# Will this change to a Trainium2 kernel pass its check?

The kernel runs 3 model parts in a row (tinystar, lstm, stablelm) on the 8 cores of one Trainium2 chip. It is written with Tile and Bass and kept as a source tree under src/, which a build step joins into one file. The check builds it, runs it in the instruction-level simulator with the race detector on, and compares the outputs with a reference. The source before the change passes.

## The change

~~~diff
--- a/src/lstm/plan.py
+++ b/src/lstm/plan.py
@@ -12,13 +12,13 @@
         Region("l.c0raw", 128 * 2, "begin", "begin"),
         Region("l.cell", c.SEQS * 4, "begin", "end"),
         Region("l.xown", 2 * c.X_BLOCKS * c.CHUNK * 2, "hand", "hand"),
-        Region("l.x0", x, "t1.up", "early"),
-        Region("l.x1", x, "t1.up", "values"),
-        Region("l.trail", c.KB * c.ROWS * 2, "t1.up", "end"),
+        Region("l.x0", x, "t1.up0", "early"),
+        Region("l.x1", x, "t1.up0", "values"),
+        Region("l.trail", c.KB * c.ROWS * 2, "t1.up0", "end"),
         Region("l.slice", 2 * c.SLOTS * c.CHUNK * 2, "hand", "end"),
         Region("l.mine", 128 * 2, "hand", "early"),
         Region("l.part", 5 * 128 * 2, "values", "end"),
-        Region("l.wos", c.KB * 128 * 2, "t1.down2", "end"),
+        Region("l.wos", c.KB * 128 * 2, "t1.down5", "end"),
         Region("l.bos", 128 * 2, "begin", "end"),
     ]
 
--- a/src/schedule.py
+++ b/src/schedule.py
@@ -15,7 +15,10 @@
 from src.stablelm.layer import StableLm
 from src.tinystar import plan as tinystar_plan
 from src.tinystar.layer import TinyStar
-STAGES = ["begin", "t0.att", "t0.up", "t0.down", "t1.att", "t1.up", "t1.down", "t1.down2", "hand", "early", "qkv", "scores", "values", "end"]
+STAGES = ["begin"]
+for _l in range(2):
+    STAGES += [f"t{_l}.att"] + [f"t{_l}.{_part}{_i}" for _part in ("up", "down") for _i in range(6)]
+STAGES += ["hand", "early", "qkv", "scores", "values", "end"]
 STATE = 7.5
 def regions():
     return consts.regions() + tinystar_plan.regions() + lstm_plan.regions() + stablelm_plan.regions()
@@ -51,10 +54,9 @@
     stream.issue(stable.keys.loads("t1.att"))
     tiny.attend(1)
     env.exchange.open(lstm.shared() + stable.shared() + homes, 16)
-    stream.issue(stable.keys.loads("t1.up"))
-    tiny.mlp(1, meanwhile=lambda: stable.keys.turn(15))
-    stream.issue(stable.keys.loads("t1.down"))
-    stream.issue(stable.keys.loads("t1.down2"))
+    tiny.mlp(1, meanwhile=lambda: stable.keys.turn(12))
+    stream.issue(stable.keys.loads("t1.down0"))
+    stream.issue(stable.w.qkv_loads())
     stream.issue(lstm.weight_slice())
 def steps(env, tiny, lstm, stable, y0, y1, outs):
     nc, rows = env.nc, tiny.result()
@@ -114,10 +116,9 @@
         stable.open()
         env.stream.hold(there)
         env.stream.issue(lstm.x_slice())
-        env.stream.issue(stable.w.qkv_loads())
         env.stream.trickle()
         env.stream.issue(stable.value_loads("hand"))
-        stable.keys.turn(8)
+        stable.keys.turn(10)
         weave.add(0, recurrence())
         weave.run()
         env.stream.pump(1e9)
--- a/src/stablelm/config.py
+++ b/src/stablelm/config.py
@@ -9,6 +9,7 @@
 RES = 4
 PIECES = 16
 PER = SEQS // PIECES
-KEYS_BY = (("t1.att", 6), ("t1.up", 8), ("t1.down", 12), ("t1.down2", 16))
+KEYS_BY = (("t1.att", 6), ("t1.up1", 9), ("t1.up3", 12), ("t1.up5", 15), ("t1.down0", 16))
 VALUES_BY = (("hand", 3), ("scores", 12), ("values", 16))
+WEIGHTS_FROM = ("t1.down1", "t1.down2", "t1.down3", "t1.down4")
 
--- a/src/stablelm/plan.py
+++ b/src/stablelm/plan.py
@@ -8,7 +8,7 @@
         Region("s.stack", 128 * 2, "begin", "begin"),
         Region("s.cols", 32 * 4, "begin", "qkv"),
         Region("s.turn", 2 * c.TURN * 4, "begin", "qkv"),
-        Region("s.x", c.HALF * 2, "t1.up", "end"),
+        Region("s.x", c.HALF * 2, "t1.up0", "end"),
         Region("s.hat", c.HALF * 2, "qkv", "qkv"),
         Region("s.h", c.KB * c.SEQS * 2, "qkv", "qkv"),
         Region("s.qk", 2 * c.SHARD * 4, "qkv", "qkv"),
@@ -26,11 +26,11 @@
         Region("s.half", c.HEADS * c.SEQS * 4, "values", "values"),
         Region("s.odd", c.HEADS * c.SEQS * 4, "values", "values"),
         Region("s.mix", 2 * c.SEQS * 2, "values", "values"),
-        Region("s.all", 16 * c.SEQS * 2, "t1.up", "end"),
-        Region("s.ys", 8 * c.SHARD * 2, "t1.up", "end"),
+        Region("s.all", 16 * c.SEQS * 2, "t1.up0", "end"),
+        Region("s.ys", 8 * c.SHARD * 2, "t1.up0", "end"),
         Region("s.res", c.SHARD * 2, "qkv", "end"),
     ]
-    out += [Region(f"s.wqkv{q}", c.KB // 4 * 3 * c.SHARD * 2, "t1.down", "qkv") for q in range(4)]
+    out += [Region(f"s.wqkv{q}", c.KB // 4 * 3 * c.SHARD * 2, c.WEIGHTS_FROM[q], "qkv") for q in range(4)]
     since = lambda table, i: next(stage for stage, n in table if i < n)
     out += [Region(f"s.k{i}", piece, since(c.KEYS_BY, max(i - 1, 0)), "scores") for i in range(c.PIECES + 1)]
     out += [Region(f"s.v{i}", piece, since(c.VALUES_BY, i), "values") for i in range(c.PIECES)]
--- a/src/tinystar/config.py
+++ b/src/tinystar/config.py
@@ -9,6 +9,7 @@
 HB = HIDDEN // P
 PIECES = 6
 DOWN_BLOCKS = HB // PIECES
+UP_COLS = DOWN_BLOCKS * P
 GROUP = 4
 GROUPS = HEADS // GROUP
 MASK_ROW, PEAK_ROW = 64, 96
--- a/src/tinystar/load.py
+++ b/src/tinystar/load.py
@@ -56,9 +56,9 @@
         yield self.o, [(self.o[:], blocks(w("w_o")), 3)]
     def up_loads(self):
         for i in range(c.PIECES):
-            t = self.env.arena.tile(f"t.wup{self.l}.{i}", [P, c.HIDDEN], BF16)
+            t = self.env.arena.tile(f"t.wup{self.l}.{i}", [P, c.KB, c.UP_COLS], BF16)
             self.up.append(t)
-            yield t, [(t[:], self.source("w_up")[i * P : (i + 1) * P, :], 2)]
+            yield t, [(t[:], blocks(self.source("w_up")[:, i * c.UP_COLS : (i + 1) * c.UP_COLS]), 2)]
     def down_loads(self):
         n = c.DOWN_BLOCKS * P
         for i in range(len(self.down), c.PIECES):
--- a/src/tinystar/mlp.py
+++ b/src/tinystar/mlp.py
@@ -3,12 +3,11 @@
 from src.tinystar import config as c
 BANKS = (2, 3, 4, 5)
 SUMS = ((0, slice(0, 512)), (1, slice(512, c.WIDTH)))
-EARLY = c.PIECES // 2
 class Mlp:
     def __init__(self, env):
         self.env = env
         self.ring = Ring(env, "up")
-        self.half, self.sums, self.added = (env.tc.alloc_semaphore(f"mlp_{n}") for n in ("half", "sums", "added"))
+        self.piece, self.sums, self.added = (env.tc.alloc_semaphore(f"mlp_{n}") for n in ("piece", "sums", "added"))
     def run(self, w, h, hid, x):
         env, nc = self.env, self.env.nc
         banks = [env.arena.bank(b, [P, P], F32, "up") for b in BANKS]
@@ -16,11 +15,13 @@
         with Section(env) as section:
             self.ring.open(section, banks, c.HB)
             self.up(w, h, hid)
-            section.finished(self.ring.full, c.HB, [h, *w.up])
+            for i in range(c.PIECES):
+                section.finished(self.ring.full, (i + 1) * c.DOWN_BLOCKS, [w.up[i]])
+                section.finished(self.piece, i + 1, [w.down[i]])
+            section.finished(self.ring.full, c.HB, [h])
             section.finished(self.ring.free, c.HB, [*banks, *env.biases.cols[1:]])
             self.down(w, hid, accs)
-            section.finished(self.half, 1, w.down[:EARLY])
-            section.finished(self.sums, 2, [hid, *w.down[EARLY:], env.biases.rows, env.consts.ones])
+            section.finished(self.sums, 2, [hid, env.biases.rows, env.consts.ones])
             for n, (acc, cols) in enumerate(accs):
                 nc.vector.wait_ge(self.sums, n + 1)
                 nc.vector.tensor_add(x[:, cols], x[:, cols], acc[:]).then_inc(self.added, 1)
@@ -28,9 +29,9 @@
     def up(self, w, h, hid):
         nc, bias = self.env.nc, self.env.biases.col("b_up", w.l)
         for n in range(c.HB):
-            acc = self.ring.fill(n)
+            acc, at = self.ring.fill(n), n % c.DOWN_BLOCKS * P
             for k in range(c.KB):
-                last = nc.tensor.matmul(acc[:], lhsT=w.up[k][:, n * P : (n + 1) * P], rhs=h[:, k, :], start=k == 0, stop=k == c.KB - 1)
+                last = nc.tensor.matmul(acc[:], lhsT=w.up[n // c.DOWN_BLOCKS][:, k, at : at + P], rhs=h[:, k, :], start=k == 0, stop=k == c.KB - 1)
             self.ring.filled(last)
             self.ring.take(nc.scalar, n)
             self.ring.taken(nc.scalar.activation(hid[:, n, :], acc[:], ACT.Gelu_apprx_tanh, bias=bias[:, n : n + 1]))
@@ -38,19 +39,13 @@
         nc, (row, ones) = self.env.nc, self.env.biases.row("b_down", w.l)
         for acc, cols in accs:
             nc.tensor.matmul(acc[:], lhsT=ones, rhs=row[:, cols], start=True, stop=False)
-        middle = EARLY * c.DOWN_BLOCKS
-        order = [(b, half) for b in range(middle) for half in range(2)]
-        order += [(b, half) for half in range(2) for b in range(middle, c.HB)]
-        seen = 0
-        for b, half in order:
-            acc, cols = accs[half]
-            if b >= seen:
-                self.ring.wait_taken(nc.tensor, b)
-                seen = b + 1
-            rhs = w.down[b // c.DOWN_BLOCKS][:, b % c.DOWN_BLOCKS, cols]
-            mm = nc.tensor.matmul(acc[:], lhsT=hid[:, b, :], rhs=rhs, start=False, stop=b == c.HB - 1)
-            if (b, half) == (middle - 1, 1):
-                mm.then_inc(self.half, 1)
-            if b == c.HB - 1:
-                mm.then_inc(self.sums, 1)
+        for b in range(c.HB):
+            piece, at = w.down[b // c.DOWN_BLOCKS], b % c.DOWN_BLOCKS
+            self.ring.wait_taken(nc.tensor, b)
+            for acc, cols in accs:
+                mm = nc.tensor.matmul(acc[:], lhsT=hid[:, b, :], rhs=piece[:, at, cols], start=False, stop=b == c.HB - 1)
+                if b == c.HB - 1:
+                    mm.then_inc(self.sums, 1)
+            if at == c.DOWN_BLOCKS - 1:
+                nc.tensor.sem_inc(self.piece, 1) if b == c.HB - 1 else mm.then_inc(self.piece, 1)
 
--- a/src/tinystar/plan.py
+++ b/src/tinystar/plan.py
@@ -2,15 +2,15 @@
 from src.tinystar import config as c
 def regions():
     out = [
-        Region("t.x", c.WIDTH * 4, "begin", "t1.down2"),
+        Region("t.x", c.WIDTH * 4, "begin", "hand"),
         Region("t.xin", c.WIDTH * 2, "begin", "t0.att"),
-        Region("t.hat", c.WIDTH * 2, "begin", "t1.up"),
-        Region("t.h", c.WIDTH * 2, "begin", "t1.up"),
+        Region("t.hat", c.WIDTH * 2, "begin", "t1.up5"),
+        Region("t.h", c.WIDTH * 2, "begin", "t1.up5"),
         Region("t.q", c.HEADS * 128 * 2, "begin", "t1.att"),
         Region("t.own", 2 * 128 * 2, "begin", "t1.att"),
         Region("t.v", 10 * 128 * 2, "begin", "t1.att"),
         Region("t.mix", c.WIDTH * 2, "begin", "t1.att"),
-        Region("t.hid", c.HIDDEN * 2, "t0.up", "t1.down2"),
+        Region("t.hid", c.HIDDEN * 2, "t0.up0", "t1.down5"),
         Region("t.which", 16 * 64 * 4, "begin", "begin"),
         Region("t.inv0", 2048, "begin", "t1.att"),
         Region("t.inv1", 2048, "begin", "t1.att"),
@@ -18,25 +18,23 @@
         Region("t.kv", 8 * 128 * 2, "begin", "t1.att"),
         Region("t.raw0", 8 * 256 * 2, "begin", "t0.att"),
         Region("t.raw1", 8 * 256 * 2, "begin", "t1.att"),
-        Region("t.rows", c.LAYERS * c.WIDTH * 2, "begin", "t1.down2"),
-        Region("t.cols0", 128 * 4, "begin", "t1.down2"),
-        Region("t.cols1", 128 * 4, "begin", "t1.down2"),
+        Region("t.rows", c.LAYERS * c.WIDTH * 2, "begin", "t1.down5"),
+        Region("t.cols0", 128 * 4, "begin", "t1.down5"),
+        Region("t.cols1", 128 * 4, "begin", "t1.down5"),
         Region("t.stack0", 128 * 2, "begin", "begin"),
         Region("t.stack1", 128 * 2, "begin", "begin"),
         Region("t.out", c.WIDTH * 2, "hand", "end"),
     ]
     out += [Region(f"t.p{i}", 1024, "begin", "t1.att") for i in range(6)]
     att = [("begin", "t0.att"), ("begin", "t1.att")]
-    up = [("begin", "t0.up"), ("t0.up", "t1.up")]
-    down = [("begin", "t0.down"), ("t0.down", "t1.down2")]
+    up, down = ("begin", "t0.up0"), ("begin", "t0.down0")
     for l in range(c.LAYERS):
         out += [
             Region(f"t.wq{l}", c.KB * c.WIDTH * 2, *att[l]),
             Region(f"t.wkv{l}", c.KB * 2 * c.HEAD * 2, *att[l]),
             Region(f"t.wo{l}", c.KB * c.WIDTH * 2, *att[l]),
         ]
-        out += [Region(f"t.wup{l}.{i}", c.HIDDEN * 2, *up[l]) for i in range(c.PIECES)]
-        last = lambda i: "t1.down" if l and i < c.PIECES // 2 else down[l][1]
-        out += [Region(f"t.wdown{l}.{i}", c.DOWN_BLOCKS * c.WIDTH * 2, down[l][0], last(i)) for i in range(c.PIECES)]
+        out += [Region(f"t.wup{l}.{i}", c.KB * c.UP_COLS * 2, up[l], f"t{l}.up{i}") for i in range(c.PIECES)]
+        out += [Region(f"t.wdown{l}.{i}", c.DOWN_BLOCKS * c.WIDTH * 2, down[l], f"t{l}.down{i}") for i in range(c.PIECES)]
     return out
 
~~~

## Review

The diff changes stages, tile lifetimes, semaphores and weight streaming. Which files lie in src/, so that the placement, stream and section code can be located?

~~~text
$ wc -l src/*
    1 src/NAME
  206 src/build.py
   56 src/common/arena.py
   27 src/common/consts.py
   12 src/common/env.py
   33 src/common/exchange.py
   36 src/common/norm.py
   12 src/common/order.py
   31 src/common/pipeline.py
   51 src/common/stream.py
   10 src/common/types.py
   36 src/common/weave.py
   19 src/lstm/config.py
   51 src/lstm/layer.py
   40 src/lstm/load.py
   31 src/lstm/output.py
   23 src/lstm/plan.py
   46 src/lstm/step.py
   11 src/main.py
  139 src/schedule.py
   91 src/stablelm/attend.py
   13 src/stablelm/config.py
   77 src/stablelm/layer.py
   59 src/stablelm/load.py
   37 src/stablelm/plan.py
   71 src/stablelm/qkv.py
  139 src/tinystar/attend.py
   17 src/tinystar/config.py
   90 src/tinystar/layer.py
   67 src/tinystar/load.py
   40 src/tinystar/masks.py
   55 src/tinystar/mlp.py
   41 src/tinystar/plan.py
   50 src/tinystar/project.py
 1718 total
~~~

The listing gave the files and their lengths, with src/schedule.py at 139 lines and src/common/arena.py at 56. How does the arena place regions and what does it do with stages?

~~~text
$ cat -n src/common/arena.py | sed -n '1,56p'
1	import random
2	from dataclasses import dataclass
3	from src.common.types import BANK_BYTES
4	SBUF_BYTES = 186 * 1024
5	ALIGN = 64
6	TRIES = 20000
7	@dataclass(frozen=True)
8	class Region:
9	    name: str
10	    bytes: int
11	    first: str
12	    last: str
13	def first_fit(order):
14	    placed, where = [], {}
15	    for name, size, first, last in order:
16	        offset = 0
17	        for lo, hi in sorted((o, o + s) for o, s, b, e in placed if b <= last and first <= e):
18	            if offset + size <= lo:
19	                break
20	            offset = max(offset, hi)
21	        placed.append((offset, size, first, last))
22	        where[name] = offset
23	    return where, max(o + s for o, s, _, _ in placed)
24	def layout(regions, stages, limit):
25	    at = {s: n for n, s in enumerate(stages)}
26	    order = [(r.name, -(-r.bytes // ALIGN) * ALIGN, at[r.first], at[r.last]) for r in regions]
27	    assert len({r[0] for r in order}) == len(order), "arena: a region is listed twice"
28	    order.sort(key=lambda r: (-r[3], r[2], -r[1]))
29	    where, high = first_fit(order)
30	    rand = random.Random(0)
31	    for _ in range(TRIES):
32	        if high <= limit:
33	            return where
34	        other = order[:]
35	        other.insert(rand.randrange(len(other)), other.pop(rand.randrange(len(other))))
36	        there, top = first_fit(other)
37	        if top <= high:
38	            order, where, high = other, there, top
39	    raise ValueError(f"arena: the plan needs {high} bytes, {limit} are there")
40	class Arena:
41	    def __init__(self, tc, stack, regions, stages):
42	        self.tc, self.nc = tc, tc.nc
43	        self.regions = {r.name: r for r in regions}
44	        self.where = layout(regions, stages, SBUF_BYTES)
45	        self.sbuf = stack.enter_context(tc.sbuf_pool(name="arena", bufs=1))
46	        self.psum = stack.enter_context(tc.psum_pool(name="banks", bufs=1))
47	    def tile(self, name, shape, dtype):
48	        size = dtype_bytes(dtype)
49	        for n in shape[1:]:
50	            size *= n
51	        assert size <= self.regions[name].bytes, f"{name}: {size} bytes asked, {self.regions[name].bytes} planned"
52	        return self.sbuf.tile(list(shape), dtype, name=name.replace(".", "_"), tag=name, offset=self.where[name])
53	    def bank(self, first, shape, dtype, name="acc"):
54	        return self.psum.tile(list(shape), dtype, name=f"{name}_b{first}", tag=f"bank{first}", offset=first * BANK_BYTES)
55	def dtype_bytes(dtype):
56	    return {"bfloat16": 2, "float32": 4, "int32": 4, "uint32": 4}[str(dtype).split(".")[-1]]
~~~

The listing gave src/schedule.py 139 lines. In what order do the loads, the layers and the stage-dependent parts run in it?

~~~text
$ cat -n src/schedule.py | sed -n '1,80p'
1	from contextlib import ExitStack
2	from itertools import islice
3	from src.common import consts
4	from src.common.arena import Arena
5	from src.common.env import Env
6	from src.common.exchange import Exchange
7	from src.common.order import by_hand
8	from src.common.stream import Stream
9	from src.common.types import BF16, P
10	from src.common.weave import Wait, Weave
11	from src.lstm import config as lstm_config
12	from src.lstm import plan as lstm_plan
13	from src.lstm.layer import Lstm
14	from src.stablelm import plan as stablelm_plan
15	from src.stablelm.layer import StableLm
16	from src.tinystar import plan as tinystar_plan
17	from src.tinystar.layer import TinyStar
18	STAGES = ["begin", "t0.att", "t0.up", "t0.down", "t1.att", "t1.up", "t1.down", "t1.down2", "hand", "early", "qkv", "scores", "values", "end"]
19	STATE = 7.5
20	def regions():
21	    return consts.regions() + tinystar_plan.regions() + lstm_plan.regions() + stablelm_plan.regions()
22	def run(tc, ins, outs):
23	    with ExitStack() as stack:
24	        env = Env(tc, stack, Arena(tc, stack, regions(), STAGES))
25	        env.consts = consts.Consts(env.arena)
26	        env.stream = Stream(env)
27	        tiny, lstm, stable = TinyStar(env, ins), Lstm(env, ins), StableLm(env, ins)
28	        y0 = tc.nc.dram_tensor("y0_rows", [P, 8, 768], BF16)[:, :, :]
29	        y1 = tc.nc.dram_tensor("y1_parts", [P, 8, 5 * P], BF16)[:, :, :]
30	        env.exchange = Exchange(env)
31	        env.exchange.open(tiny.shared(), 2)
32	        tokens(env, tiny, lstm, stable, ins, [y0, y1])
33	        steps(env, tiny, lstm, stable, y0, y1, outs)
34	        env.exchange.close()
35	def tokens(env, tiny, lstm, stable, ins, homes):
36	    w, stream = tiny.w, env.stream
37	    tiny.begin(ins)
38	    stream.issue(w[0].query_loads())
39	    stream.hold(tiny.project(0))
40	    for loads in (w[0].out_loads, w[0].up_loads, w[0].down_loads, w[1].query_loads, w[1].out_loads):
41	        stream.issue(loads())
42	    tiny.attend(0)
43	    lstm.begin()
44	    stable.begin()
45	    stream.issue(w[1].up_loads())
46	    tiny.mlp(0)
47	    stream.issue(islice(w[1].down_loads(), 3))
48	    tiny.project(1)
49	    stream.issue(w[1].down_loads())
50	    stream.issue(lstm.w.gate_loads())
51	    stream.issue(stable.keys.loads("t1.att"))
52	    tiny.attend(1)
53	    env.exchange.open(lstm.shared() + stable.shared() + homes, 16)
54	    stream.issue(stable.keys.loads("t1.up"))
55	    tiny.mlp(1, meanwhile=lambda: stable.keys.turn(15))
56	    stream.issue(stable.keys.loads("t1.down"))
57	    stream.issue(stable.keys.loads("t1.down2"))
58	    stream.issue(lstm.weight_slice())
59	def steps(env, tiny, lstm, stable, y0, y1, outs):
60	    nc, rows = env.nc, tiny.result()
61	    weave = Weave(env, 7)
62	    part = env.arena.tile("l.part", [P, 5, P], BF16)
63	    def recurrence():
64	        lstm.open_pair(0)
65	        gates = lstm.recur(0)
66	        nc.scalar.preload_act_table_set("exp_and_others")
67	        yield 3.0
68	        yield Wait(6.5)
69	        lstm.drive(steps=1, first=0)
70	        lstm.finish(0, gates)
71	        stable.keys.turn(4)
72	        yield 2.5
73	        lstm.drive(steps=1, first=1)
74	        yield 2.5
75	        yield Wait(3.4)
76	        for i in range(1, lstm_config.STEPS):
77	            lstm.finish(i, lstm.recur(i))
78	            if i < 3:
79	                stable.keys.turn(3)
80	            yield 1.6
~~~

The listing gave src/common/stream.py 51 lines. How does the stream issue, hold and pace loads, and on which queues?

~~~text
$ cat -n src/common/stream.py | sed -n '1,51p'
1	import math
2	from src.common.order import SYNC
3	RING, DEPTH = 3, 3
4	class Stream:
5	    def __init__(self, env):
6	        self.env, self.count, self.gate, self.queue = env, 0, None, []
7	        self.full()
8	        self.ring = [[env.tc.alloc_semaphore(f"stream{i}_{j}") for j in range(DEPTH)] for i in range(RING)]
9	    def full(self):
10	        self.width, self.depth, self.finer = RING, DEPTH, 1
11	    def trickle(self):
12	        self.width, self.depth, self.finer = 2, 1, 2
13	    def hold(self, inst):
14	        self.gate = inst
15	    def later(self, loads):
16	        self.queue.append(loads)
17	    def pump(self, megabytes, after=None):
18	        if after is not None:
19	            self.hold(after)
20	        while self.queue and megabytes > 0:
21	            load = next(self.queue[0], None)
22	            if load is None:
23	                self.queue.pop(0)
24	                continue
25	            megabytes -= sum(math.prod(part.shape) for part, _, _ in load[1]) * 2e-6
26	            self.issue([load])
27	    def need(self, tiles, count):
28	        while len(tiles) < count:
29	            assert self.queue, "a load is missing from the queue"
30	            self.pump(0.1)
31	    def issue(self, loads):
32	        for tile, parts, *others in loads:
33	            pieces = [piece for part, source, cuts in parts for piece in cut(part, source, cuts * self.finer)]
34	            sems = self.ring[self.count % self.width][: min(self.depth, len(pieces))]
35	            self.count += 1
36	            done = {(sem, 16 * len(pieces[i :: self.depth])): [tile, *others] for i, sem in enumerate(sems)}
37	            with self.env.tc.tile_critical(done=done):
38	                if self.gate is not None:
39	                    self.env.tc.add_manual_dep(self.env.tc.active_crit_inst, self.gate.ins.name, SYNC, reason="stream hold")
40	                    self.gate = None
41	                for n, (out, source) in enumerate(pieces):
42	                    sem, before = sems[n % self.depth], n // self.depth
43	                    if before:
44	                        self.env.nc.sync.wait_ge(sem, 16 * before)
45	                    self.env.nc.sync.dma_start(out=out, in_=source).then_inc(sem, 16)
46	def cut(part, source, cuts):
47	    cuts = math.gcd(cuts, part.shape[1])
48	    size = part.shape[1] // cuts
49	    return [(part[:, i * size : (i + 1) * size], source[:, i * size : (i + 1) * size]) for i in range(cuts)]
50	def blocks(source):
51	    return source.rearrange("(k p) n -> p k n", p=128)
~~~

The listing gave src/common/pipeline.py 31 lines. What do Ring and Section wait on and declare?

~~~text
$ cat -n src/common/pipeline.py | sed -n '1,31p'
1	class Section:
2	    def __init__(self, env):
3	        self.done = {}
4	        self.guard = env.tc.tile_critical(done=self.done)
5	    def __enter__(self):
6	        self.guard.__enter__()
7	        return self
8	    def __exit__(self, *error):
9	        return self.guard.__exit__(*error)
10	    def finished(self, sem, count, tiles):
11	        self.done.setdefault((sem, count), []).extend(tiles)
12	class Ring:
13	    def __init__(self, env, name):
14	        self.env = env
15	        self.full, self.free = (env.tc.alloc_semaphore(f"{name}_{n}") for n in ("full", "free"))
16	    def open(self, section, banks, count):
17	        self.banks = banks
18	        section.finished(self.full, count, [])
19	        section.finished(self.free, count, [])
20	    def fill(self, n):
21	        if n >= len(self.banks):
22	            self.env.nc.tensor.wait_ge(self.free, n - len(self.banks) + 1)
23	        return self.banks[n % len(self.banks)]
24	    def filled(self, matmul):
25	        matmul.then_inc(self.full, 1)
26	    def take(self, engine, n):
27	        engine.wait_ge(self.full, n + 1)
28	    def taken(self, inst):
29	        inst.then_inc(self.free, 1)
30	    def wait_taken(self, engine, n):
31	        engine.wait_ge(self.free, n + 1)
~~~

The arena lets regions share bytes only where their stage intervals are disjoint, and each stream load is a critical with its own done counts. What does stable.keys.loads do with a stage name, and what does turn need?

~~~text
$ cat -n src/stablelm/load.py | sed -n '1,59p'
1	from src.common.stream import blocks
2	from src.common.types import BF16, F32, P
3	from src.stablelm import config as c
4	class Weights:
5	    def __init__(self, env, ins):
6	        self.env, self.ins, self.qkv, self.o = env, ins, [], []
7	    def biases(self):
8	        nc, arena, ins = self.env.nc, self.env.arena, self.ins
9	        self.rows = arena.tile("s.rows", [1, 3, c.SHARD], BF16)
10	        for i, n in enumerate("qkv"):
11	            nc.gpsimd.dma_start(out=self.rows[:, i, :], in_=ins[f"stablelm_b_{n}"].rearrange("(n p) -> n p", n=1))
12	        stack = arena.tile("s.stack", [32, P], BF16)
13	        for i, n in enumerate(("g_a", "b_a")):
14	            nc.gpsimd.dma_start(out=stack[16 * i : 16 * i + 16, :], in_=ins["stablelm_" + n].rearrange("(n p) -> n p", p=P))
15	        turned = arena.bank(7, [P, 32], BF16, "cols")
16	        nc.tensor.transpose(turned[:], stack[:], self.env.consts.ident[0:32, 0:32])
17	        self.cols = arena.tile("s.cols", [P, 32], F32)
18	        nc.vector.tensor_copy(self.cols[:], turned[:])
19	        both = self.env.small([1, 2, c.TURN], BF16, "angles")
20	        for i, n in enumerate(("cos", "sin")):
21	            nc.gpsimd.dma_start(out=both[:, i, :], in_=ins["stablelm_" + n])
22	        spread = arena.bank(6, [P, 2, c.TURN], F32, "angles")
23	        nc.tensor.matmul(spread[:], lhsT=self.env.consts.ones[0:1, :], rhs=both[:], start=True, stop=True)
24	        self.turn = arena.tile("s.turn", [P, 2, c.TURN], F32)
25	        nc.vector.tensor_copy(self.turn[:], spread[:])
26	    def qkv_loads(self):
27	        for q in range(4):
28	            t = self.env.arena.tile(f"s.wqkv{q}", [P, c.KB // 4, 3, c.SHARD], BF16)
29	            rows = slice(q * c.WIDTH // 4, (q + 1) * c.WIDTH // 4)
30	            self.qkv.append(t)
31	            yield t, [(t[:, :, i, :], blocks(self.ins[f"stablelm_w_{n}"][rows]), 1) for i, n in enumerate("qkv")]
32	    def out_loads(self):
33	        t = self.env.arena.tile("s.wo", [P, c.KB, c.SHARD], BF16)
34	        self.o.append(t)
35	        yield t, [(t[:], blocks(self.ins["stablelm_w_o"]), 4)]
36	def cache_piece(env, past, name, i):
37	    tile = env.arena.tile(name, [P, c.PER, 256], BF16)
38	    rows = past[i * c.PER : (i + 1) * c.PER].rearrange("b h s e -> b (h s e)").rearrange("b (p f) -> p b f", p=P)
39	    return tile, [(tile[:], rows, 1)]
40	class Keys:
41	    def __init__(self, env, past):
42	        self.env, self.past, self.raw, self.turned, self.units = env, past, [], [], self.work()
43	    def loads(self, stage):
44	        while len(self.raw) < dict(c.KEYS_BY)[stage]:
45	            load = cache_piece(self.env, self.past, f"s.k{len(self.raw) + 1}", len(self.raw))
46	            self.raw.append(load[0])
47	            yield load
48	    def work(self):
49	        for i in range(c.PIECES):
50	            to = self.env.arena.tile(f"s.k{i}", [P, c.PER, 2, c.RES, 32], BF16)
51	            self.turned.append(to)
52	            by_block = self.raw[i][:].rearrange("p b (r two e) -> p b two r e", r=c.RES, two=2)
53	            for b in range(0, c.PER, 4):
54	                for two in range(2):
55	                    self.env.nc.vector.transpose(to[:, b : b + 4, two], by_block[:, b : b + 4, two])
56	                yield
57	    def turn(self, units):
58	        for _ in range(units):
59	            next(self.units, None)
~~~

The stream lines show sync-queue DMA only, in issue order. How does src/tinystar/mlp.py use its semaphores and banks before the change?

~~~text
$ cat -n src/tinystar/mlp.py | sed -n '1,55p'
1	from src.common.pipeline import Ring, Section
2	from src.common.types import ACT, F32, P
3	from src.tinystar import config as c
4	BANKS = (2, 3, 4, 5)
5	SUMS = ((0, slice(0, 512)), (1, slice(512, c.WIDTH)))
6	EARLY = c.PIECES // 2
7	class Mlp:
8	    def __init__(self, env):
9	        self.env = env
10	        self.ring = Ring(env, "up")
11	        self.half, self.sums, self.added = (env.tc.alloc_semaphore(f"mlp_{n}") for n in ("half", "sums", "added"))
12	    def run(self, w, h, hid, x):
13	        env, nc = self.env, self.env.nc
14	        banks = [env.arena.bank(b, [P, P], F32, "up") for b in BANKS]
15	        accs = [(env.arena.bank(b, [P, cols.stop - cols.start], F32, "sum"), cols) for b, cols in SUMS]
16	        with Section(env) as section:
17	            self.ring.open(section, banks, c.HB)
18	            self.up(w, h, hid)
19	            section.finished(self.ring.full, c.HB, [h, *w.up])
20	            section.finished(self.ring.free, c.HB, [*banks, *env.biases.cols[1:]])
21	            self.down(w, hid, accs)
22	            section.finished(self.half, 1, w.down[:EARLY])
23	            section.finished(self.sums, 2, [hid, *w.down[EARLY:], env.biases.rows, env.consts.ones])
24	            for n, (acc, cols) in enumerate(accs):
25	                nc.vector.wait_ge(self.sums, n + 1)
26	                nc.vector.tensor_add(x[:, cols], x[:, cols], acc[:]).then_inc(self.added, 1)
27	            section.finished(self.added, 2, [x, *(acc for acc, _ in accs)])
28	    def up(self, w, h, hid):
29	        nc, bias = self.env.nc, self.env.biases.col("b_up", w.l)
30	        for n in range(c.HB):
31	            acc = self.ring.fill(n)
32	            for k in range(c.KB):
33	                last = nc.tensor.matmul(acc[:], lhsT=w.up[k][:, n * P : (n + 1) * P], rhs=h[:, k, :], start=k == 0, stop=k == c.KB - 1)
34	            self.ring.filled(last)
35	            self.ring.take(nc.scalar, n)
36	            self.ring.taken(nc.scalar.activation(hid[:, n, :], acc[:], ACT.Gelu_apprx_tanh, bias=bias[:, n : n + 1]))
37	    def down(self, w, hid, accs):
38	        nc, (row, ones) = self.env.nc, self.env.biases.row("b_down", w.l)
39	        for acc, cols in accs:
40	            nc.tensor.matmul(acc[:], lhsT=ones, rhs=row[:, cols], start=True, stop=False)
41	        middle = EARLY * c.DOWN_BLOCKS
42	        order = [(b, half) for b in range(middle) for half in range(2)]
43	        order += [(b, half) for half in range(2) for b in range(middle, c.HB)]
44	        seen = 0
45	        for b, half in order:
46	            acc, cols = accs[half]
47	            if b >= seen:
48	                self.ring.wait_taken(nc.tensor, b)
49	                seen = b + 1
50	            rhs = w.down[b // c.DOWN_BLOCKS][:, b % c.DOWN_BLOCKS, cols]
51	            mm = nc.tensor.matmul(acc[:], lhsT=hid[:, b, :], rhs=rhs, start=False, stop=b == c.HB - 1)
52	            if (b, half) == (middle - 1, 1):
53	                mm.then_inc(self.half, 1)
54	            if b == c.HB - 1:
55	                mm.then_inc(self.sums, 1)
~~~

Hazards to close: (a) the last piece is signalled by a separate nc.tensor.sem_inc rather than by a matmul; (b) several thresholds of one semaphore in one done map; (c) new byte sharing between weights and keys; (d) sync queue order; (e) 12 key turns with six loads issued. Hazard (a) turns on when a standalone semaphore increment on an engine fires relative to an earlier matmul on it. Which lines in docs/ speak of done thresholds, or of instructions such as nop or semaphore instructions passing unfinished work on an engine?

~~~text
$ grep -rnE 'done=|in flight|in-flight|standalone|semaphore instruction|retire|completes? in order|in.order compl|EventSemaphore' docs
(library or docs, not printed)
~~~

The uses of w.up and w.down seen so far lie in mlp.py. How do the weight loads in src/tinystar/load.py shape, source and time the tiles?

~~~text
$ cat -n src/tinystar/load.py | sed -n '1,67p'
1	from src.common.stream import blocks
2	from src.common.types import BF16, F32, P
3	from src.tinystar import config as c
4	def load_tokens(env, x_in):
5	    nc, arena = env.nc, env.arena
6	    raw = arena.tile("t.xin", [P, c.WIDTH], BF16)
7	    for i in range(2):
8	        rows = env.ds(env.pid * c.CHUNK + i * c.TOKENS // 2, c.CHUNK)
9	        nc.sync.dma_start(out=raw[i * c.CHUNK : (i + 1) * c.CHUNK, :], in_=x_in[rows, :])
10	    x = arena.tile("t.x", [P, c.WIDTH], F32)
11	    nc.vector.tensor_copy(x[:], raw[:])
12	    return x
13	class Biases:
14	    def __init__(self, env, ins):
15	        nc, arena, self.env = env.nc, env.arena, env
16	        get = lambda name: ins["tinystar_" + name]
17	        self.rows = arena.tile("t.rows", [P, c.LAYERS, c.WIDTH], BF16)
18	        self.stacks, self.cols = [], []
19	        for i, names in enumerate(c.STACKS):
20	            stack = arena.tile(f"t.stack{i}", [P, P], BF16)
21	            nc.gpsimd.memset(stack[:], 0.0)
22	            for name in names:
23	                at, n, width = c.COL[name]
24	                rows = get(name).rearrange("l (n p) -> (l n) p", p=width)
25	                queue = nc.scalar if i else nc.sync
26	                queue.dma_start(out=stack[at : at + c.LAYERS * n, 0:width], in_=rows)
27	            self.stacks.append(stack)
28	            self.cols.append(arena.tile(f"t.cols{i}", [P, P], F32))
29	            for name in ("b_q", "b_o") if i == 0 else ("b_down",):
30	                at = c.ROW[name]
31	                nc.scalar.dma_start(out=self.rows[at : at + 1], in_=get(name).unsqueeze(0))
32	    def turn(self, i):
33	        turned = self.env.arena.bank(7, [P, P], BF16, "cols")
34	        self.env.nc.tensor.transpose(turned[:], self.stacks[i][:], self.env.consts.ident[:])
35	        self.env.nc.vector.tensor_copy(self.cols[i][:], turned[:])
36	    def col(self, name, l):
37	        at, n, width = c.COL[name]
38	        cols = next(t for t, names in zip(self.cols, c.STACKS) if name in names)
39	        return cols[0:width, at + l * n : at + (l + 1) * n]
40	    def row(self, name, l):
41	        at = slice(c.ROW[name], c.ROW[name] + 1)
42	        return self.rows[at, l], self.env.consts.ones[at]
43	class Weights:
44	    def __init__(self, env, ins, l):
45	        self.env, self.l, self.up, self.down = env, l, [], []
46	        self.source = lambda name: ins["tinystar_" + name][l]
47	    def query_loads(self):
48	        arena, w, l = self.env.arena, self.source, self.l
49	        self.kv = arena.tile(f"t.wkv{l}", [P, 2, c.KB, c.HEAD], BF16)
50	        yield self.kv, [(self.kv[:, i], blocks(w(name)), 1) for i, name in enumerate(("w_k", "w_v"))]
51	        self.q = arena.tile(f"t.wq{l}", [P, c.KB, c.WIDTH], BF16)
52	        yield self.q, [(self.q[:], blocks(w("w_q")), 3)]
53	    def out_loads(self):
54	        arena, w, l = self.env.arena, self.source, self.l
55	        self.o = arena.tile(f"t.wo{l}", [P, c.KB, c.WIDTH], BF16)
56	        yield self.o, [(self.o[:], blocks(w("w_o")), 3)]
57	    def up_loads(self):
58	        for i in range(c.PIECES):
59	            t = self.env.arena.tile(f"t.wup{self.l}.{i}", [P, c.HIDDEN], BF16)
60	            self.up.append(t)
61	            yield t, [(t[:], self.source("w_up")[i * P : (i + 1) * P, :], 2)]
62	    def down_loads(self):
63	        n = c.DOWN_BLOCKS * P
64	        for i in range(len(self.down), c.PIECES):
65	            t = self.env.arena.tile(f"t.wdown{self.l}.{i}", [P, c.DOWN_BLOCKS, c.WIDTH], BF16)
66	            self.down.append(t)
67	            yield t, [(t[:], blocks(self.source("w_down")[i * n : (i + 1) * n, :]), 2)]
~~~

src/tinystar/load.py issues up pieces in order 0 to 5, each a whole tile with two cuts, and line 64 resumes the down pieces. The grep pointed to docs/trainium-docs/programming-models/02-tile.md lines 118 to 172 for sections. What rules does it set on the values of done, on reused semaphores and on separate increments?

~~~text
$ cat -n docs/trainium-docs/programming-models/02-tile.md | sed -n '116,176p'
(library or docs, not printed)
~~~

Lines 147 to 168 of 02-tile.md count values from the section's entry, speak of a largest listed value, and ask that a tile really is finished at its value. The key and sequence sizes are still open. What are PER and the piece count on the lines of src/stablelm/config.py?

~~~text
$ cat -n src/stablelm/config.py | sed -n '1,13p'
1	from src.common.types import P
2	SEQS, WIDTH, HEADS, HEAD, PAST = 128, 2048, 4, 64, 128
3	SHARD = HEADS * HEAD
4	KB = WIDTH // P
5	HALF = 1024
6	EPS = 1e-06
7	SCALE = 0.125
8	TURN = 8
9	RES = 4
10	PIECES = 16
11	PER = SEQS // PIECES
12	KEYS_BY = (("t1.att", 6), ("t1.up", 8), ("t1.down", 12), ("t1.down2", 16))
13	VALUES_BY = (("hand", 3), ("scores", 12), ("values", 16))
~~~

PER is 8, so a piece is two turn units, and six loads cover 12 turns. Hazard (e) is closed; (a) is still open. Does anything in docs/ state that such an increment passes ahead of engine work?

~~~text
$ grep -rnE '(sequencer|NX).{0,120}(semaphore|increment|pass(es)? )|[Dd]rain.{0,80}(before|increment|pipeline)|sem_only' docs/trainium-docs/engines
(library or docs, not printed)
~~~

No line showed what each race class reports. Known: mlp_piece mixes increments of matmuls with a bare one. Which outcome does the check give?

## Verdict

1. The change cuts w_up by columns, frees w.up piece by piece through counts of the ring's full semaphore and w.down through mlp_piece, moves the wqkv loads from steps to tokens, and issues the key loads after the first six behind mlp(1).
2. Shapes agree: a source column slice through blocks gives [P, KB, UP_COLS], and the matmul indexes the same block.
3. Keys: PER is 8, so a piece is two turn units; turn(12) needs six raw tiles, which t1.att issues (KEYS_BY). Later loads are issued after mlp(1). Hazard (e) is closed.
4. 02-tile.md (lines 147 to 168) speaks of a largest listed value and asks that each tile really is finished at its value. src/common/arena.py shares bytes by stage.
5. Before, w.down was freed by increments carried by matmuls (mlp.py lines 52 to 55). Now five increments of mlp_piece ride on matmuls and the sixth is a bare nc.tensor.sem_inc. Line 333 of 02-vector-engine.md, on the Vector engine, names a semaphore op among the instructions that the sequencer handles alone; on PE too, this one likely does not wait for the queued matmuls.
6. It can then stand in for one of the five, so a DMA wait for an intermediate count can be met by different increments; w.down[5] can also be freed while still read, a data race. The first wait likely meets the mixed increments, so semaphore race weighs most.
7. Open: the exact layout and whether memory fits, the detector's rules, and the remaining queue order.

Forecast: semaphore race.

## The check

~~~text
tile_stack_tinystar_lstm_stablelm.py: 32 modules, 1541 lines
E   concourse.bass_interp.WorkerRaceCondition: Worker process crashed during simulation: 1 (exit code 1), 2 (exit code 1), 3 (exit code 1), 4 (exit code 1), 5 (exit code 1), 6 (exit code 1), 7 (exit code 1), 8 (exit code 1)
E   Worker 1 raised bass_rust.SemaphoreRace: SP (I-9322) waits for semaphore $112 mlp_piece >= 4, which can be met by PE (I-1135) (incremented it to 1), PE (I-1147) (incremented it to 2), PE (I-1159) (incremented it to 3), PE (I-1171) (incremented it to 4) and also by PE (I-1135) (incremented it to 1), PE (I-1147) (incremented it to 2), PE (I-1159) (incremented it to 3), PE (I-1196) (incremented it to 6): on hardware the wait may pass after either.
E   (The other workers' errors are in this exception's `raised`, and on stderr.)
1 failed
~~~

## Finding the cause

The run gave the semaphore race: an SP wait for mlp_piece >= 4 can be met by the bare PE increment I-1196 in place of the fourth piece's. How do the changed lines of src/tinystar/mlp.py list and make the piece increments, exactly?

~~~text
$ cat -n src/tinystar/mlp.py | sed -n '1,51p'
1	from src.common.pipeline import Ring, Section
2	from src.common.types import ACT, F32, P
3	from src.tinystar import config as c
4	BANKS = (2, 3, 4, 5)
5	SUMS = ((0, slice(0, 512)), (1, slice(512, c.WIDTH)))
6	class Mlp:
7	    def __init__(self, env):
8	        self.env = env
9	        self.ring = Ring(env, "up")
10	        self.piece, self.sums, self.added = (env.tc.alloc_semaphore(f"mlp_{n}") for n in ("piece", "sums", "added"))
11	    def run(self, w, h, hid, x):
12	        env, nc = self.env, self.env.nc
13	        banks = [env.arena.bank(b, [P, P], F32, "up") for b in BANKS]
14	        accs = [(env.arena.bank(b, [P, cols.stop - cols.start], F32, "sum"), cols) for b, cols in SUMS]
15	        with Section(env) as section:
16	            self.ring.open(section, banks, c.HB)
17	            self.up(w, h, hid)
18	            for i in range(c.PIECES):
19	                section.finished(self.ring.full, (i + 1) * c.DOWN_BLOCKS, [w.up[i]])
20	                section.finished(self.piece, i + 1, [w.down[i]])
21	            section.finished(self.ring.full, c.HB, [h])
22	            section.finished(self.ring.free, c.HB, [*banks, *env.biases.cols[1:]])
23	            self.down(w, hid, accs)
24	            section.finished(self.sums, 2, [hid, env.biases.rows, env.consts.ones])
25	            for n, (acc, cols) in enumerate(accs):
26	                nc.vector.wait_ge(self.sums, n + 1)
27	                nc.vector.tensor_add(x[:, cols], x[:, cols], acc[:]).then_inc(self.added, 1)
28	            section.finished(self.added, 2, [x, *(acc for acc, _ in accs)])
29	    def up(self, w, h, hid):
30	        nc, bias = self.env.nc, self.env.biases.col("b_up", w.l)
31	        for n in range(c.HB):
32	            acc, at = self.ring.fill(n), n % c.DOWN_BLOCKS * P
33	            for k in range(c.KB):
34	                last = nc.tensor.matmul(acc[:], lhsT=w.up[n // c.DOWN_BLOCKS][:, k, at : at + P], rhs=h[:, k, :], start=k == 0, stop=k == c.KB - 1)
35	            self.ring.filled(last)
36	            self.ring.take(nc.scalar, n)
37	            self.ring.taken(nc.scalar.activation(hid[:, n, :], acc[:], ACT.Gelu_apprx_tanh, bias=bias[:, n : n + 1]))
38	    def down(self, w, hid, accs):
39	        nc, (row, ones) = self.env.nc, self.env.biases.row("b_down", w.l)
40	        for acc, cols in accs:
41	            nc.tensor.matmul(acc[:], lhsT=ones, rhs=row[:, cols], start=True, stop=False)
42	        for b in range(c.HB):
43	            piece, at = w.down[b // c.DOWN_BLOCKS], b % c.DOWN_BLOCKS
44	            self.ring.wait_taken(nc.tensor, b)
45	            for acc, cols in accs:
46	                mm = nc.tensor.matmul(acc[:], lhsT=hid[:, b, :], rhs=piece[:, at, cols], start=False, stop=b == c.HB - 1)
47	                if b == c.HB - 1:
48	                    mm.then_inc(self.sums, 1)
49	            if at == c.DOWN_BLOCKS - 1:
50	                nc.tensor.sem_inc(self.piece, 1) if b == c.HB - 1 else mm.then_inc(self.piece, 1)
~~~

Lines 46 to 50 of src/tinystar/mlp.py confirm it: the last block's matmuls already carry sums, and line 50 adds a bare sem_inc for the sixth piece. Does the kernel pass when mlp_piece counts five matmul increments and sums covers the last piece?

The check names mlp_piece: an SP wait for >= 4 can be met by PE increments one to four, and also by increments one to three plus I-1196, the one that brought it to 6. In src/tinystar/mlp.py line 50, set by the change, the sixth increment is a bare nc.tensor.sem_inc, since each matmul of the last block already carries sums (line 48). The other five ride on matmuls and land when those complete. The bare one is likely executed by the sequencer while earlier down matmuls still run, so it can replace the fourth piece's increment. It also fails to show that w.down[5] has been read. Line 20 hands each count to Tile as proof that a piece is free. The sums value 2 comes from the second matmul of the last block and is true proof for w.down[5].

~~~diff
--- a/src/tinystar/mlp.py
+++ b/src/tinystar/mlp.py
@@ -17,11 +17,12 @@
             self.up(w, h, hid)
             for i in range(c.PIECES):
                 section.finished(self.ring.full, (i + 1) * c.DOWN_BLOCKS, [w.up[i]])
-                section.finished(self.piece, i + 1, [w.down[i]])
+                if i < c.PIECES - 1:
+                    section.finished(self.piece, i + 1, [w.down[i]])
             section.finished(self.ring.full, c.HB, [h])
             section.finished(self.ring.free, c.HB, [*banks, *env.biases.cols[1:]])
             self.down(w, hid, accs)
-            section.finished(self.sums, 2, [hid, env.biases.rows, env.consts.ones])
+            section.finished(self.sums, 2, [hid, w.down[-1], env.biases.rows, env.consts.ones])
             for n, (acc, cols) in enumerate(accs):
                 nc.vector.wait_ge(self.sums, n + 1)
                 nc.vector.tensor_add(x[:, cols], x[:, cols], acc[:]).then_inc(self.added, 1)
@@ -46,6 +47,6 @@
                 mm = nc.tensor.matmul(acc[:], lhsT=hid[:, b, :], rhs=piece[:, at, cols], start=False, stop=b == c.HB - 1)
                 if b == c.HB - 1:
                     mm.then_inc(self.sums, 1)
-            if at == c.DOWN_BLOCKS - 1:
-                nc.tensor.sem_inc(self.piece, 1) if b == c.HB - 1 else mm.then_inc(self.piece, 1)
+            if at == c.DOWN_BLOCKS - 1 and b < c.HB - 1:
+                mm.then_inc(self.piece, 1)
 
~~~

The kernel likely passes. Each section adds exactly five to mlp_piece, all from matmuls on PE in order, which matches the largest listed value, and w.down[5] is freed at sums 2. The build already got through, so memory fits; a second fault hidden behind this race remains possible.

~~~text
tile_stack_tinystar_lstm_stablelm.py: 32 modules, 1542 lines
Relative error of output 0 in the simulator: 4.519e-03
Relative error of output 1 in the simulator: 4.793e-03
Relative error of output 2 in the simulator: 5.906e-03
1 passed
~~~

The fix was run again with one part left out at a time (lines of the changed kernel):
- src/tinystar/mlp.py:20: needed; without it: E   AssertionError: tile_critical(done=...) (traced at src/common/pipeline.py:6): the body adds 5 to Sem112 (mlp_piece), but done= lists 6
- src/tinystar/mlp.py:24: not needed, the check passes without it.
- src/tinystar/mlp.py:49: needed; without it: E   AssertionError: tile_critical(done=...) (traced at src/common/pipeline.py:6): the body adds 6 to Sem112 (mlp_piece), but done= lists 5

What is left of the fix, which passes:

~~~diff
--- a/src/tinystar/mlp.py
+++ b/src/tinystar/mlp.py
@@ -17,7 +17,8 @@
             self.up(w, h, hid)
             for i in range(c.PIECES):
                 section.finished(self.ring.full, (i + 1) * c.DOWN_BLOCKS, [w.up[i]])
-                section.finished(self.piece, i + 1, [w.down[i]])
+                if i < c.PIECES - 1:
+                    section.finished(self.piece, i + 1, [w.down[i]])
             section.finished(self.ring.full, c.HB, [h])
             section.finished(self.ring.free, c.HB, [*banks, *env.biases.cols[1:]])
             self.down(w, hid, accs)
@@ -46,6 +47,6 @@
                 mm = nc.tensor.matmul(acc[:], lhsT=hid[:, b, :], rhs=piece[:, at, cols], start=False, stop=b == c.HB - 1)
                 if b == c.HB - 1:
                     mm.then_inc(self.sums, 1)
-            if at == c.DOWN_BLOCKS - 1:
-                nc.tensor.sem_inc(self.piece, 1) if b == c.HB - 1 else mm.then_inc(self.piece, 1)
+            if at == c.DOWN_BLOCKS - 1 and b < c.HB - 1:
+                mm.then_inc(self.piece, 1)
 
~~~

## Why

In src/tinystar/mlp.py the change counts mlp_piece up once per w.down piece. Five increments per section ride on matmuls; the sixth was a bare nc.tensor.sem_inc. The run raised SemaphoreRace: SP's wait for mlp_piece >= 4 could be met by the increments to 1, 2, 3 and 4, or by those to 1, 2, 3 and 6. With the bare increment removed and five counts listed, the check passed. Those edits went together; leaving either out stopped the build on a count mismatch, so no run isolates the increment alone. The check also passed with w.down[-1] unlisted, and no run reports a data race on that tile. In these runs, the semaphores counting the down matmuls held where matmuls carried all their increments, and mlp_piece raced where a bare increment joined them.

Read before the verdict: src/common/arena.py:1-56, src/schedule.py:1-80, src/common/stream.py:1-51, src/common/pipeline.py:1-31, src/stablelm/load.py:1-59, src/tinystar/mlp.py:1-55, src/tinystar/load.py:1-67, docs/trainium-docs/programming-models/02-tile.md:116-176, src/stablelm/config.py:1-13.
